# Will this change to a Trainium2 kernel pass its check?

The kernel runs 3 model parts in a row (tinyllama, hgrn, minicpm2) on the 8 cores of one Trainium2 chip. It is written with Tile and Bass and kept as a source tree under src/, which a build step joins into one file. The check builds it, runs it in the instruction-level simulator with the race detector on, and compares the outputs with a reference. The source before the change passes.

## The change

~~~diff
--- a/src/minicpm2/plan.py
+++ b/src/minicpm2/plan.py
@@ -28,9 +28,9 @@
 LOADS = [
     Load("k_past", "upA", "proj2B", _past("minicpm2_k_past")),
     Load("wq3", "gatesB", "qkv3", by_ktiles(KT, 320, 4, lambda ins: [(at, ins["minicpm2_w_" + x]) for at, x in ((0, "q"), (192, "k"), (256, "v"))])),
-    Load("v_past", "up2", "mix", _past("minicpm2_v_past")),
+    Load("v_past", "tail", "mix", _past("minicpm2_v_past")),
     Load("wp3", "tail", "proj3", rows_192("minicpm2_w_o_own")),
-    Load("wgu3", "tail", "up3", by_ktiles(KT, 960, 1, lambda ins: [(0, ins["minicpm2_w_gate"]), (480, ins["minicpm2_w_up"])])),
+    Load("wgu3", "qkv3", "up3", by_ktiles(KT, 960, 1, lambda ins: [(0, ins["minicpm2_w_gate"]), (480, ins["minicpm2_w_up"])])),
     Load("wd3", "qkv3", "up3", [([120, 4, 1536], _down)]),
 ]
 EXCHANGES = {
--- a/src/schedule.py
+++ b/src/schedule.py
@@ -16,7 +16,7 @@
     ("part1A", "y0gA", "y0g sums A"),
     ("zA", "part1B", "xg2A", "xg2 sums A", "y0gB", "y0g sums B"),
     ("zB", "xg2B", "xg2 sums B", "part2A", "part2T", "x3"),
-    ("y0A", "m", "part2D", "x4", "y0B", "y1A", "y1B", "y2"),
+    ("y0A", "y0B", "part2D", "m", "x4", "y1A", "y1B", "y2"),
 )
 ORDERED = {getattr(mybir.EngineType, e) for e in ("PE", "Activation", "DVE", "Pool", "SP")}
 ANY = tuple(range(7))
@@ -99,16 +99,14 @@
     down, projected = mlp2.down(cx, A, ANY), project2.run(cx, B, 6)
     some(up, 1)
     go(up)
-    cx.stream.hold(some(down, 1))
-    cx.stream.feed("v_past")
-    some(down, 5)
+    some(down, 6)
     some(projected, 1)
     cx.spare = (2, 3)
     some(turning, 4)
     go(projected, down, turning)
     tail, scale = mlp2.up(cx, TAIL, B, ANY, early=True), mlp2.row(cx, B)
     cx.stream.hold(some(tail, 1))
-    cx.stream.feed("wp3", "wgu3")
+    cx.stream.feed("v_past", "wp3")
     go(scale, tail, mlp2.down(cx, TAIL, ANY))
 def minicpm2(cx):
     body = (unit for stage in (mlp2.up(cx, BODY, B, (0, 1, 2)), mlp2.down(cx, BODY, (0, 1, 2))) for unit in stage)
@@ -118,18 +116,13 @@
     some(body, 1)
     asking = qkv3.run(cx)
     cx.stream.hold(some(asking, 1))
-    cx.stream.feed("wd3")
-    some(body, 1)
-    go(asking, finish1.store(cx, A, 6))
+    cx.stream.feed("wgu3", "wd3")
+    some(body, 2)
+    go(asking, finish1.store(cx, A, 6), finish1.store(cx, B, 5))
     scored = scores.run(cx)
     some(scored, 1)
-    some(body, 1)
-    go(scored)
-    go(mix.run(cx))
-    go(body, project3.run(cx))
-    go(finish2.reduce(cx, BODY, B, 2))
-    matmul.keep_warm(cx, 5120, 3)
-    up = mlp3.up(cx)
-    some(up, 1)
-    go(finish1.store(cx, B, 6), finish2.store(cx, A, 2), finish2.store(cx, B, 0), up, mlp3.down(cx), finish3.run(cx))
+    go(body, scored, mix.run(cx))
+    go(finish2.reduce(cx, BODY, B, 2), project3.run(cx), finish2.store(cx, A, 2), finish2.store(cx, B, 0))
+    matmul.keep_warm(cx, 7168, 3)
+    go(mlp3.up(cx), mlp3.down(cx), finish3.run(cx))
 
~~~

## Review

Nothing has been printed yet beyond the change itself, which edits src/minicpm2/plan.py and src/schedule.py. What do the whole of the scheduling functions and that tuple look like before the change?

~~~text
$ cat -n src/schedule.py | sed -n '1,80p'
1	from concourse import bass, mybir
2	from src.common import arena, consts, matmul, vectors
3	from src.common.chunks import A, B, BODY, TAIL
4	from src.common.ctx import BF16, F32, Ctx
5	from src.common.exchange import Exchange
6	from src.common.stream import Stream
7	from src.common.weave import run as go, some
8	from src.tinyllama import plan as p1, inputs, qkv as qkv1, attention, project as project1, mlp as mlp1, finish as finish1
9	from src.hgrn import plan as p2, gates, scan, project as project2, mlp as mlp2, finish as finish2
10	from src.minicpm2 import plan as p3, cache, qkv as qkv3, scores, mix, project as project3, mlp as mlp3, finish as finish3
11	LOADS = p1.LOADS + p2.LOADS + p3.LOADS
12	BUFFERS = consts.BUFFERS + p1.BUFFERS + p2.BUFFERS + p3.BUFFERS + [b for load in LOADS for b in load.buffers()]
13	EXCHANGES = p1.EXCHANGES | p2.EXCHANGES | p3.EXCHANGES
14	GROUPS = (
15	    ("mixA", "mixB", "xg1A", "xg1B", "xg1 sums A", "xg1 sums B"),
16	    ("part1A", "y0gA", "y0g sums A"),
17	    ("zA", "part1B", "xg2A", "xg2 sums A", "y0gB", "y0g sums B"),
18	    ("zB", "xg2B", "xg2 sums B", "part2A", "part2T", "x3"),
19	    ("y0A", "m", "part2D", "x4", "y0B", "y1A", "y1B", "y2"),
20	)
21	ORDERED = {getattr(mybir.EngineType, e) for e in ("PE", "Activation", "DVE", "Pool", "SP")}
22	ANY = tuple(range(7))
23	def run(tc, ins, outs):
24	    places = arena.solve(BUFFERS)
25	    with tc.tile_pool(name="arena", bufs=1) as sbuf, tc.psum_pool(name="banks", bufs=1) as psum:
26	        cx = Ctx(tc, dict(ins), outs, sbuf, psum, places)
27	        owned = bass.ds((cx.pid % 6) * 256, 256)
28	        for name in ("hgrn_w_o", "minicpm2_w_o"):
29	            cx.ins[name + "_own"] = cx.ins[name][:, owned]
30	        cx.stream = Stream(cx, LOADS)
31	        with tc.manual_schedule(engines=ORDERED):
32	            start(cx)
33	            hgrn(cx, tinyllama(cx))
34	            minicpm2(cx)
35	            cx.exchange.finish()
36	def start(cx):
37	    consts.warm(cx)
38	    consts.identity(cx, "ident", BF16)
39	    consts.identity(cx, "ident32", F32)
40	    inputs.load(cx)
41	    inputs.load_small(cx)
42	    vectors.load(cx)
43	    cx.stream.feed("wo1", "wgu1")
44	    cx.exchange = Exchange(cx, [[(name, EXCHANGES[name]) for name in group] for group in GROUPS])
45	def tinyllama(cx):
46	    qkv1.run(cx)
47	    consts.build(cx)
48	    attention.run(cx, {1: lambda: attention.send(cx, A), 2: lambda: attention.send(cx, B)})
49	    vectors.turn(cx)
50	    gates.prepare(cx)
51	    first, second = project1.run(cx, A, 0), project1.run(cx, B, 1)
52	    some(first, 1)
53	    some(second, 1)
54	    go(first, second)
55	    up, scale = mlp1.up_by_rows(cx, A), mlp1.row(cx, A)
56	    cx.stream.hold(some(up, 1))
57	    cx.stream.feed("wd1", "wg2", "wp2", "wgu2", "k_past")
58	    some(up, 6)
59	    some(scale, 1)
60	    some(up, 3)
61	    go(scale)
62	    some(up, 4)
63	    scale, down = mlp1.row(cx, B), mlp1.down(cx, A, ANY)
64	    some(scale, 1)
65	    go(up)
66	    up = mlp1.up(cx, B, early=True)
67	    some(up, 1)
68	    go(scale)
69	    some(up, 1)
70	    go(down)
71	    return up
72	def hgrn(cx, up):
73	    summed = finish1.reduce(cx, A, 6)
74	    some(up, 2)
75	    some(summed, 1)
76	    some(up, 1)
77	    go(summed)
78	    go(up)
79	    cx.stream.feed("wgu2_rest")
80	    p2.join_ends(cx)
~~~

The listing showed GROUPS where the last tuple puts m second and y0B fifth before the change. What is left of src/schedule.py, where does the old code place hold, feed and the finish units?

~~~text
$ cat -n src/schedule.py | sed -n '78,134p'
78	    go(up)
79	    cx.stream.feed("wgu2_rest")
80	    p2.join_ends(cx)
81	    go(gates.run(cx, A, (0, 1, 2, 3, 4)), scan.run(cx, A))
82	    down, projected = mlp1.down(cx, B, ANY), project2.run(cx, A, 6)
83	    go(down)
84	    turning = cache.turn(cx, lambda: cx.spare)
85	    cx.spare = (2, 3)
86	    some(turning, 6)
87	    go(projected)
88	    summed, up, scale = finish1.reduce(cx, B, 6), mlp2.up(cx, A, A, (0, 1, 4, 5), early=True), mlp2.row(cx, A)
89	    some(summed, 1)
90	    some(scale, 1)
91	    some(up, 1)
92	    go(summed, scale)
93	    some(up, 1)
94	    gated = gates.run(cx, B, (0, 1, 2, 3, 4))
95	    cx.stream.hold(some(gated, 1))
96	    cx.stream.feed("wd2", "wq3")
97	    go(gated, scan.run(cx, B))
98	    qkv3.prepare(cx)
99	    down, projected = mlp2.down(cx, A, ANY), project2.run(cx, B, 6)
100	    some(up, 1)
101	    go(up)
102	    cx.stream.hold(some(down, 1))
103	    cx.stream.feed("v_past")
104	    some(down, 5)
105	    some(projected, 1)
106	    cx.spare = (2, 3)
107	    some(turning, 4)
108	    go(projected, down, turning)
109	    tail, scale = mlp2.up(cx, TAIL, B, ANY, early=True), mlp2.row(cx, B)
110	    cx.stream.hold(some(tail, 1))
111	    cx.stream.feed("wp3", "wgu3")
112	    go(scale, tail, mlp2.down(cx, TAIL, ANY))
113	def minicpm2(cx):
114	    body = (unit for stage in (mlp2.up(cx, BODY, B, (0, 1, 2)), mlp2.down(cx, BODY, (0, 1, 2))) for unit in stage)
115	    go(finish2.reduce(cx, A, A, 6))
116	    some(body, 1)
117	    go(finish2.reduce(cx, TAIL, B, 6))
118	    some(body, 1)
119	    asking = qkv3.run(cx)
120	    cx.stream.hold(some(asking, 1))
121	    cx.stream.feed("wd3")
122	    some(body, 1)
123	    go(asking, finish1.store(cx, A, 6))
124	    scored = scores.run(cx)
125	    some(scored, 1)
126	    some(body, 1)
127	    go(scored)
128	    go(mix.run(cx))
129	    go(body, project3.run(cx))
130	    go(finish2.reduce(cx, BODY, B, 2))
131	    matmul.keep_warm(cx, 5120, 3)
132	    up = mlp3.up(cx)
133	    some(up, 1)
134	    go(finish1.store(cx, B, 6), finish2.store(cx, A, 2), finish2.store(cx, B, 0), up, mlp3.down(cx), finish3.run(cx))
~~~

Lines 78 to 134 showed body on banks 0, 1 and 2. How does src/common/ctx.py create tiles and PSUM banks?

~~~text
$ grep -rnE . src/common/ctx.py
1:from concourse import mybir
2:BF16, F32, I32 = mybir.dt.bfloat16, mybir.dt.float32, mybir.dt.int32
3:ALU, ACT = mybir.AluOpType, mybir.ActivationFunctionType
4:BANK = 2048
5:class Ctx:
6:    def __init__(self, tc, ins, outs, sbuf, psum, places):
7:        self.tc, self.nc, self.ins, self.outs = tc, tc.nc, ins, outs
8:        self.sbuf, self.psum, self.places = sbuf, psum, places
9:        self.live, self.turns = {}, {}
10:        self.pid = self.nc.sync.partition_id()
11:    def tile(self, name, shape, dtype, chunk=""):
12:        place = name + chunk if name + chunk in self.places else name
13:        offset, step, slots = self.places[place]
14:        turn = self.turns.get(place, 0)
15:        self.turns[place] = turn + 1
16:        size = 2 if dtype == BF16 else 4
17:        for n in shape[1:]:
18:            size *= n
19:        assert size <= step, f"{name}: {size} bytes in a buffer of {step}"
20:        t = self.sbuf.tile(list(shape), dtype, offset=offset + (turn % slots) * step, name=f"{name}{turn}")
21:        self.live[name + chunk] = t
22:        return t
23:    def __getitem__(self, name):
24:        return self.live[name]
25:    def bank(self, shape, dtype, ring):
26:        turn = self.turns.get(ring, 0)
27:        self.turns[ring] = turn + 1
28:        return self.psum.tile(list(shape), dtype, offset=ring[turn % len(ring)] * BANK, name=f"bank{ring[turn % len(ring)]}")
~~~

Line 7 of src/schedule.py imports run as go and some from src/common/weave.py. How do these two functions interleave the units of several generators, and in what order?

~~~text
$ grep -rnE . src/common/weave.py
1:def run(*stages):
2:    for stage in stages:
3:        for _ in stage:
4:            pass
5:def some(stage, units):
6:    out = None
7:    for _ in range(units):
8:        out = next(stage, None)
9:    return out
~~~

src/common/weave.py lines 1 to 4 run stages one after another. Where do the units of src/hgrn/mlp.py yield, write part2 and send, now that body runs earlier?

~~~text
$ cat -n src/hgrn/mlp.py | sed -n '1,32p'
1	from src.common import glu, matmul, norm
2	from src.common.chunks import within
3	from src.common.ctx import BF16, F32
4	from src.hgrn.config import D, KT, OWNERS
5	def row(cx, whole):
6	    return norm.gathered_row(cx, cx["sums_allxg2" + whole.name][:OWNERS], whole.groups, D, "row4", (7,), whole.name)
7	def up(cx, part, whole, ring, early=False):
8	    x = cx["xg2_all" + whole.name]
9	    tokens = within(part, whole)
10	    hid = cx.tile("hid2", [128, 4, part.n], BF16, part.name)
11	    ktiles = [(k, x[:, k // 2, (k % 2) * whole.n + tokens.start : (k % 2) * whole.n + tokens.stop]) for k in range(KT)]
12	    for i in range(4):
13	        ps = cx.bank([128, 2, part.n], F32, ring)
14	        for side, at in enumerate((i * 128, 512 + i * 128)):
15	            last = matmul.accumulate(cx, [(ps[:, side], lambda k, at=at: cx.stream.ktile("wgu2", k, "wgu2_rest")[:, at : at + 128])], ktiles)
16	        if early and i == 0:
17	            yield last
18	        glu.gated_pair(cx, ps[:], cx["row4" + whole.name][:, tokens], hid[:, i, :])
19	        yield
20	def down(cx, part, ring):
21	    nc, hid, n = cx.nc, cx["hid2" + part.name], part.n
22	    out = cx.tile("part2", [128, 8, 2, n], BF16)
23	    nc.gpsimd.memset(out[:, OWNERS:], 0.0)
24	    for s in range(OWNERS):
25	        ps = cx.bank([128, 2, n], F32, ring)
26	        for m in range(2):
27	            at = s * 256 + m * 128
28	            matmul.accumulate(cx, [(ps[:, m], lambda k, at=at: cx.stream.ktile("wd2", k)[:, at : at + 128])], [(k, hid[:, k, :]) for k in range(4)])
29	        (nc.scalar.copy if s % 2 else nc.vector.tensor_copy)(out[:, s], ps[:])
30	        yield
31	    recv = cx["recv2" + part.name]
32	    cx.exchange.send("part2" + part.name, [(recv[:], out[:].rearrange("p s m t -> p s (m t)"), "R p S f -> S p R f")], form="rearrange")
~~~

src/schedule.py lines 119 to 123 showed asking driven by one unit, then a load, then the rest. What units, tiles, banks and sends does src/minicpm2/qkv.py hold?

~~~text
$ cat -n src/minicpm2/qkv.py | sed -n '1,58p'
1	from src.common import norm, transpose, vectors
2	from src.common.ctx import ALU, BF16, F32
3	from src.minicpm2.config import D, GROUP, KT, OWNERS, ROWS, SEQS
4	def prepare(cx):
5	    nc = cx.nc
6	    a = cx.tile("angles3", [SEQS, 2, 32], BF16)
7	    for i, name in enumerate(("minicpm2_cos", "minicpm2_sin")):
8	        nc.scalar.dma_start(out=a[:, i, :], in_=cx.ins[name][0].partition_broadcast(SEQS))
9	    nc.gpsimd.memset(cx.tile("qz", [128, 940], BF16)[:], 0.0)
10	    for name, n in (("new_v", 64), ("p_new", ROWS)):
11	        nc.gpsimd.memset(cx.tile(name, [128, n], BF16)[:], 0.0)
12	    own = cx.tile("own3", [ROWS, SEQS], BF16)
13	    nc.gpsimd.memset(own[:], 1.0)
14	    for base, step in ((0, 1), (GROUP - 1, -1)):
15	        nc.gpsimd.affine_select(out=own[:], in_=own[:], compare_op=ALU.is_ge, fill=0.0, base=base, pattern=[[-GROUP * step, SEQS]], channel_multiplier=step)
16	def gained(cx, gathered, gain, name):
17	    h = cx.tile(name, [128, OWNERS, 2, SEQS], BF16)
18	    at = vectors.ROWS[gain]
19	    g = cx["vec"][:, at : at + KT].rearrange("p (c m) -> p c m", m=2).unsqueeze(3).to_broadcast([128, OWNERS, 2, SEQS])
20	    x = gathered[:, :OWNERS, 0:48].rearrange("p c (m t) -> p c m t", m=2)
21	    cx.nc.vector.tensor_tensor(out=h[:], in0=x, in1=g, op=ALU.mult)
22	    sums = norm.total(cx, gathered[0:SEQS, :OWNERS, 48:50].bitcast(F32))
23	    return h, norm.scale_columns(cx, sums[:], D)
24	def run(cx):
25	    nc = cx.nc
26	    h, scale = gained(cx, cx["x3_all"], "minicpm2_g_a", "h3")
27	    ps = cx.bank([SEQS, 320], F32, (0,))
28	    for k in range(KT):
29	        last = nc.tensor.matmul(ps[:], lhsT=h[:, k // 2, k % 2, :], rhs=cx.stream.ktile("wq3", k), start=k == 0, stop=k == KT - 1)
30	    yield last
31	    flat = cx.tile("flat3", [SEQS, 5, 2, 32], F32)
32	    nc.vector.tensor_scalar(out=flat[:], in0=ps[:].rearrange("t (h s e) -> t h s e", s=2, e=32), scalar1=scale[:], scalar2=None, op0=ALU.mult)
33	    nc.gpsimd.tensor_copy(cx["new_v"][:SEQS], flat[:, 4].rearrange("t s e -> t (s e)"))
34	    turned = _rotate(cx, flat)
35	    yield
36	    _place(cx, turned)
37	def _rotate(cx, flat):
38	    nc, a = cx.nc, cx["angles3"]
39	    cos, sin = (a[:, i, :].unsqueeze(1).to_broadcast([SEQS, 8, 32]) for i in range(2))
40	    out = cx.tile("turned3", [SEQS, 4, 2, 32], BF16)
41	    heads = flat[:, 0:4].rearrange("t h s e -> t (h s) e")
42	    straight, crossed = cx.tile("rot3", [SEQS, 4, 2, 32], F32), cx.tile("rot3", [SEQS, 4, 2, 32], F32)
43	    nc.vector.tensor_tensor(out=straight[:].rearrange("t h s e -> t (h s) e"), in0=heads, in1=cos, op=ALU.mult)
44	    nc.vector.tensor_tensor(out=crossed[:].rearrange("t h s e -> t (h s) e"), in0=heads, in1=sin, op=ALU.mult)
45	    nc.vector.tensor_tensor(out=out[:, :, 0], in0=straight[:, :, 0], in1=crossed[:, :, 1], op=ALU.subtract)
46	    nc.vector.tensor_tensor(out=out[:, :, 1], in0=straight[:, :, 1], in1=crossed[:, :, 0], op=ALU.add)
47	    return out
48	def _place(cx, turned):
49	    nc, kT, qz = cx.nc, cx["kT3"], cx["qz"]
50	    ps = cx.bank([64, 4, SEQS], BF16, (1,))
51	    for n in range(4):
52	        transpose.to_bank(cx, ps[:, n, :], [(0, turned[:, n].rearrange("t s e -> t (s e)"))])
53	    for two in range(2):
54	        rows = slice(two * 64, two * 64 + 64)
55	        to = qz[rows, two * 3 : two * 3 + 936].rearrange("p (j r) -> p j r", r=78)[:, :, 0:3]
56	        src = ps[:, 0:3, two::2].rearrange("p g j -> p j g")
57	        nc.vector.tensor_scalar(out=to, in0=src, scalar1=0.125, scalar2=None, op0=ALU.mult)
58	        nc.vector.tensor_copy(kT[rows, :, 640], ps[:, 3, two::2])
~~~

The files showed asking holding bank 0 from src/minicpm2/qkv.py line 27 until its read at line 32, while the change puts the fourth unit of mlp2.up, on ring (0, 1, 2), in between. Does the first unit of src/minicpm2/scores.py leave reads of its bank for go(body, scored), where mlp2.down takes ring (0, 1, 2)?

~~~text
$ cat -n src/minicpm2/scores.py | sed -n '1,13p'
1	from src.common import softmax
2	from src.common.ctx import BF16, F32
3	from src.minicpm2.config import PAIRS, ROWS
4	def run(cx):
5	    nc, kT, qz = cx.nc, cx["kT3"], cx["qz"]
6	    ps = cx.bank([ROWS, 1024], F32, (2,))
7	    for lo, hi in ((0, 512), (512, 641)):
8	        for j in range(PAIRS):
9	            nc.tensor.matmul(ps[:, lo:hi], lhsT=qz[:, 72 * j : 72 * j + 72], rhs=kT[:, j, lo:hi], start=j == 0, stop=j == PAIRS - 1)
10	    yield
11	    p = cx.tile("p3", [ROWS, 642], BF16)
12	    softmax.normalise(cx, p[:, 0:641], softmax.exponents(cx, ps[:, 0:641], p[:, 0:641]))
13	    yield
~~~

Lines 6, 10 and 12 of src/minicpm2/scores.py show the bank of unit one read in unit two, with body between them in the change. The two bank overlaps now depend on how Tile treats a tile placed on an address of an older tile that is read later in emission order. Where do the pages in docs/ speak of the release of a tile, of explicit offset placement, and of deadlock?

~~~text
$ grep -rnE 'offset=|releas|deadlock|overlap' docs
(library or docs, not printed)
~~~

The grep pointed to docs/trainium-docs/programming-models/02-tile.md lines 48 to 54 on tiles placed by offset. What follows there if a later tile covers the bytes of an older one that is read afterwards?

~~~text
$ cat -n docs/trainium-docs/programming-models/02-tile.md | sed -n '26,86p'
(library or docs, not printed)
~~~

02-tile.md line 48 showed that the first write of a tile placed by offset waits for the last use of any tile that was written there before it. Which engine runs each step of src/common/glu.py, which mlp2.up calls between the bank write and the read by asking?

~~~text
$ grep -rnE . src/common/glu.py
1:from src.common.ctx import ACT, ALU, BF16, F32
2:def silu_scaled(cx, ps, scale, out):
3:    nc, (rows, n) = cx.nc, ps.shape
4:    pre = cx.tile("pre", [128, n], F32)
5:    nc.vector.tensor_tensor(out=pre[:rows], in0=ps, in1=scale, op=ALU.mult)
6:    nc.scalar.activation(out=out, in_=pre[:rows], func=ACT.Silu)
7:def gated_pair(cx, ps, scale, out):
8:    nc, n = cx.nc, ps.shape[2]
9:    pre, side = cx.tile("pre", [128, 2, n], F32), cx.tile("side", [128, n], BF16)
10:    nc.vector.tensor_tensor(out=pre[:], in0=ps, in1=scale.unsqueeze(1).to_broadcast([128, 2, n]), op=ALU.mult)
11:    nc.scalar.activation(out=side[:], in_=pre[:, 0], func=ACT.Silu)
12:    nc.vector.tensor_tensor(out=out, in0=side[:], in1=pre[:, 1], op=ALU.mult)
13:def gated_split(cx, ps, scale, out):
14:    nc, n = cx.nc, ps.shape[1]
15:    pre, lift, side = cx.tile("pre", [64, n], F32), cx.tile("lift", [64, n], BF16), cx.tile("side", [64, n], BF16)
16:    nc.vector.tensor_tensor(out=pre[:], in0=ps[0:64], in1=scale[0:64], op=ALU.mult)
17:    nc.scalar.activation(out=side[:], in_=pre[:], func=ACT.Silu)
18:    nc.vector.tensor_tensor(out=lift[:], in0=ps[64:128], in1=scale[64:128], op=ALU.mult)
19:    nc.vector.tensor_tensor(out=out, in0=side[:], in1=lift[:], op=ALU.mult)
~~~

02-tile.md line 48 makes the first write of a bank wait for the last use of its older tile. On which engine do the exponents in src/common/softmax.py read the bank of scores?

~~~text
$ grep -rnE . src/common/softmax.py
1:from concourse import mybir
2:from src.common.ctx import ACT, ALU, F32
3:def exponents(cx, scores, weights):
4:    nc, n = cx.nc, scores.shape[0]
5:    low = cx.tile("tiny", [n, 1], F32)
6:    nc.vector.reduce_max(out=low[:], in_=scores, axis=mybir.AxisListType.X, negate=True)
7:    total = cx.tile("tiny", [n, 1], F32)
8:    nc.scalar.activation(out=weights, in_=scores, func=ACT.Exp, bias=low[:], accum_out=total[:])
9:    return total
10:def normalise(cx, weights, total, engine=None):
11:    nc = cx.nc
12:    inverse = cx.tile("tiny", [total.shape[0], 1], F32)
13:    nc.vector.reciprocal(inverse[:], total[:])
14:    (engine or nc.vector).tensor_scalar(out=weights, in0=weights, scalar1=inverse[:], scalar2=None, op0=ALU.mult)
~~~

02-tile.md lines 48 and 62 speak of waits and of a stopped compile. Where does that page say how manual_schedule keeps the emission order of an engine, given the ORDERED set of src/schedule.py line 21?

~~~text
$ grep -rnE manual_schedule docs/trainium-docs/programming-models/02-tile.md
(library or docs, not printed)
~~~

glu.py line 10 and softmax.py lines 6 and 8 read on vector and scalar; 02-tile.md lines 62 and 184 give a compile stop and a fixed order, each listed engine kept in written order. Does the check stop on the two PSUM cycles of banks 0 and 2?

## Verdict

1. The change draws body units 3 and 4 between the two halves of qkv3.run, and all of mlp2.down between the two halves of scores.run. The old schedule drew one unit in each gap and ran down after mix.
2. The tuple (0, 1, 2) is written in src/schedule.py at line 114 alone, so mlp2.up takes banks 0, 1, 2, 0 (src/hgrn/mlp.py line 13). Unit 4 takes bank 0, while src/minicpm2/qkv.py line 27 holds it until the vector read at line 32.
3. The first write of a tile placed by offset waits for the last use of any tile that was written there before it (02-tile.md line 48), and inside the manual_schedule region each listed engine keeps its written order (line 184). Unit 4's matmuls wait for the vector read at qkv.py line 32; that read stands on vector behind glu.py line 10 of unit 4, which waits for those matmuls. This is a cycle.
4. The second cycle: down's s=1 has turn 5, so bank 2, held by scores.py line 6. Its matmuls wait for Exp (softmax.py line 8), which stands on scalar behind the s=1 copy (hgrn/mlp.py line 29).
5. The arena's new layout and bank 5 stay open, weighed below the cycles.

Forecast: deadlock.

## The check

~~~text
tile_stack_tinyllama_hgrn_minicpm2.py: 41 modules, 1381 lines
E   concourse.bass_interp.DeadlockException: Deadlock detected!
E   Tile bank0_3182 (needed by I-3183, InstMatmult from src/common/matmul.py:7) is waiting for a slot of tag 'offset=0 bytes=2048 bufs=1 align_bytes=32' of pool 'banks' (bufs=1); all of that tag's slots are held by bank0_3062.
E   If the tiles on a line above must be live at the same time, raise bufs= for their tag or give some of them another tag.
E   If tiles on the same bytes must be live at the same time, give one of them other bytes, for example with offset= or a larger ring window.
Core 0 deadlocked waiting for tile slot bank0_3182 (space=PSUM, bytes=262144, tag=Some("offset=0 bytes=2048 bufs=1 align_bytes=32_banks_98")) in I-3183
(cores stuck: [0]; every core's waits and its program are in check.log)
1 failed
~~~

## Finding the cause

The message names bank0_3182, waiting for the slot held by bank0_3062, for a matmul of src/common/matmul.py line 7, as the bank 0 cycle would. Curing that leaves other orders: which stages and slots does src/common/consts.py give y_own, tiny, pre and side?

~~~text
$ grep -rnE . src/common/consts.py
1:from src.common.ctx import ALU, BF16, F32
2:from src.common.timeline import FIRST, LAST
3:MASKED = -(2.0**100)
4:BUFFERS = [
5:    ("ident", 256, FIRST, LAST),
6:    ("ident32", 512, FIRST, LAST),
7:    ("ones32", 512, FIRST, LAST),
8:    ("ones", 2, FIRST, LAST),
9:    ("warm", 1024, FIRST, LAST),
10:    ("turn", 256, FIRST, "attn"),
11:    ("mask", 256, FIRST, "attn"),
12:    ("vec_rows", 256, FIRST, "proj"),
13:    ("vec", 34 * 4, FIRST, LAST),
14:    ("tiny", 32, FIRST, LAST, 40),
15:    ("sums", 768, "proj", "proj3", 3),
16:    ("sums_all", 768, FIRST, "proj3", 4),
17:    ("pre", 1536, "upA", "proj3", 2),
18:    ("side", 384, "upA", "proj3", 2),
19:    ("lift", 384, "upA", "proj3", 2),
20:    ("sq", 768, "proj", "tail", 2),
21:    ("y_own", 1024, "up2", LAST, 2),
22:]
23:def _diagonal(nc, t, value, base, columns):
24:    nc.gpsimd.affine_select(out=t, in_=t, compare_op=ALU.not_equal, fill=value, base=base, pattern=[[-1, columns]], channel_multiplier=1)
25:def identity(cx, name, dtype):
26:    t = cx.tile(name, [128, 128], dtype)
27:    cx.nc.gpsimd.memset(t[:], 0.0)
28:    _diagonal(cx.nc, t[:], 1.0, 0, 128)
29:def warm(cx):
30:    cx.nc.vector.memset(cx.tile("warm", [128, 512], BF16)[:], 0.0)
31:def build(cx):
32:    nc = cx.nc
33:    nc.vector.memset(cx.tile("ones32", [128, 128], F32)[:], 1.0)
34:    nc.vector.memset(cx.tile("ones", [128, 1], BF16)[:], 1.0)
35:    t = cx.tile("turn", [128, 128], BF16)
36:    nc.gpsimd.memset(t[:], 0.0)
37:    for block in range(4):
38:        up = block % 2 == 0
39:        _diagonal(nc, t[:, block * 32 : block * 32 + 32], -1.0 if up else 1.0, -32 * block + (-32 if up else 32), 32)
40:    nc.vector.memset(cx.tile("ones_row", [1, 192], BF16)[:], 1.0)
(43 lines in all)
~~~

consts.py lines 14 to 21 give tiny 40 slots, pre and side 2 slots up to proj3, y_own 2 slots from up2 on, in stages wide enough for the new places. Which instructions and source lines does check.log tie to bank0_3062 and to the matmul I-3183?

~~~text
$ grep -rnE 'bank0_3062|bank0_3182|I-3183|qkv.py:3|glu.py:10' check.log
2:Core 0, ins I-3184, InstMatmult from src/common/matmul.py:7 deadlocked waiting for instruction I-3183, InstMatmult from src/common/matmul.py:7 to start in instruction I-3184
36:Core 0, ins I-3209, InstTensorTensor from src/common/glu.py:10 deadlocked waiting for instruction I-3206, InstMatmult from src/common/matmul.py:7 to complete in instruction I-3209
37:Core 0, ins I-3209, InstTensorTensor from src/common/glu.py:10 deadlocked waiting for instruction I-3194, InstMatmult from src/common/matmul.py:7 to complete in instruction I-3209
38:Core 0, ins I-3210, InstActivation from src/common/glu.py:11 deadlocked waiting for instruction I-3209, InstTensorTensor from src/common/glu.py:10 to complete in instruction I-3210
40:Core 0, ins I-3211, InstTensorTensor from src/common/glu.py:12 deadlocked waiting for instruction I-3209, InstTensorTensor from src/common/glu.py:10 to complete in instruction I-3211
41:Core 0, ins I-3213, InstTensorScalarPtr from src/minicpm2/qkv.py:32 deadlocked waiting for instruction I-3211, InstTensorTensor from src/common/glu.py:12 to start in instruction I-3213
42:Core 0, ins I-3214, InstTensorCopy from src/minicpm2/qkv.py:33 deadlocked waiting for instruction I-3213, InstTensorScalarPtr from src/minicpm2/qkv.py:32 to complete in instruction I-3214
43:Core 0, ins I-3218, InstTensorTensor from src/minicpm2/qkv.py:43 deadlocked waiting for instruction I-3213, InstTensorScalarPtr from src/minicpm2/qkv.py:32 to complete in instruction I-3218
44:Core 0, ins I-3219, InstTensorTensor from src/minicpm2/qkv.py:44 deadlocked waiting for instruction I-3213, InstTensorScalarPtr from src/minicpm2/qkv.py:32 to complete in instruction I-3219
104:Core 0, ins I-3240, BassTileSwitchBlock from src/common/exchange.py:64 deadlocked waiting for instruction I-3214, InstTensorCopy from src/minicpm2/qkv.py:33 to start in instruction I-3240
592:Core 0, ins I-3941, InstMatmult from src/common/matmul.py:7 deadlocked waiting for instruction I-3183, InstMatmult from src/common/matmul.py:7 to start in instruction I-3941
594:Core 0, ins I-3942, InstMatmult from src/common/matmul.py:7 deadlocked waiting for instruction I-3183, InstMatmult from src/common/matmul.py:7 to start in instruction I-3942
596:Core 0, ins I-3943, InstMatmult from src/common/matmul.py:7 deadlocked waiting for instruction I-3183, InstMatmult from src/common/matmul.py:7 to start in instruction I-3943
599:Core 0, ins I-3944, InstMatmult from src/common/matmul.py:7 deadlocked waiting for instruction I-3183, InstMatmult from src/common/matmul.py:7 to start in instruction I-3944
602:Core 0, ins I-3945, InstMatmult from src/common/matmul.py:7 deadlocked waiting for instruction I-3183, InstMatmult from src/common/matmul.py:7 to start in instruction I-3945
605:Core 0, ins I-3946, InstMatmult from src/common/matmul.py:7 deadlocked waiting for instruction I-3183, InstMatmult from src/common/matmul.py:7 to start in instruction I-3946
[cut]
~~~

consts.py lines 14 to 21 leave the m tiles to other files. Which banks and tiles does src/minicpm2/mix.py use, and does it hold a bank over a yield, if it follows body and the second unit of scores?

~~~text
$ cat -n src/minicpm2/mix.py | sed -n '1,39p'
1	from src.common import transpose
2	from src.common.ctx import ALU, BF16, F32
3	from src.minicpm2.config import BLOCKS, ROWS, SEQS
4	from src.minicpm2.plan import past
5	def run(cx):
6	    nc, p, new_v = cx.nc, cx["p3"], cx["new_v"]
7	    ps = cx.bank([128, BLOCKS, ROWS], BF16, (4,))
8	    for k in range(BLOCKS):
9	        transpose.to_bank(cx, ps[:, k, :], [(0, p[:, k * 128 : k * 128 + 128])])
10	    spread = cx.tile("spread3", [ROWS, SEQS], BF16)
11	    nc.vector.tensor_tensor(out=spread[:], in0=cx["own3"][:], in1=p[:, 640:641].to_broadcast([ROWS, SEQS]), op=ALU.mult)
12	    new = cx.bank([SEQS, ROWS], BF16, (5,))
13	    transpose.to_bank(cx, new, [(0, spread[:])])
14	    pT, p_new = cx.tile("pT3", [128, BLOCKS, ROWS], BF16), cx["p_new"]
15	    nc.vector.tensor_copy(pT[:], ps[:])
16	    nc.scalar.copy(p_new[:SEQS], new[:])
17	    yield
18	    out = cx.bank([128, 6, 64], F32, (6,))
19	    nc.vector.memset(out[:], 0.0)
20	    for q in range(6):
21	        for k in range(BLOCKS + 1):
22	            for i in range(4):
23	                b = 4 * q + i
24	                weights, values = (pT[:, k], past(cx, "v_past", b, k)) if k < BLOCKS else (p_new, new_v[:])
25	                nc.tensor.matmul(out[32 * i : 32 * i + 3, q, :], lhsT=weights[:, 3 * b : 3 * b + 3], rhs=values, start=k == 0, stop=k == BLOCKS)
26	    yield
27	    _send(cx, out)
28	def _send(cx, out):
29	    nc = cx.nc
30	    m4 = cx.tile("m4", [128, 6, 64], BF16)
31	    nc.vector.tensor_copy(m4[:], out[:])
32	    ps = cx.bank([64, 6, 128], BF16, (0,))
33	    for q in range(6):
34	        transpose.to_bank(cx, ps[:, q, :], [(0, m4[:, q, :])])
35	    mA, mB = cx.tile("mA", [128, SEQS], BF16), cx.tile("mB", [64, SEQS], BF16)
36	    for g, to in enumerate((mA[0:64], mA[64:128], mB[:])):
37	        src = ps[:].rearrange("p q (i r) -> p q i r", r=32)[:, :, :, g]
38	        nc.vector.tensor_copy(to.rearrange("p (q i) -> p q i", i=4), src)
39	    cx.exchange.send_192("m", cx["m_full"], cx["m_half"], mA[:], mB[:])
~~~

Which banks, tiles and matrices does src/minicpm2/project.py use between finish2.reduce and the two finish2.store units of the change?

~~~text
$ cat -n src/minicpm2/project.py | sed -n '1,22p'
1	from src.common import matmul, norm
2	from src.common.ctx import ACT, ALU, BF16, F32
3	from src.common.chunks import TAIL
4	from src.hgrn.project import ktiles
5	from src.minicpm2.config import DEPTH, SEQS
6	def run(cx):
7	    nc, y = cx.nc, cx["y1"]
8	    banks = [cx.bank([128, SEQS], F32, (1 + m,)) for m in range(2)]
9	    targets = [(banks[m][:], lambda k, m=m: cx.stream.ktile("wp3", k)[:, m * 128 : m * 128 + 128]) for m in range(2)]
10	    for target in targets:
11	        matmul.accumulate(cx, [target], ktiles(cx["m_full"], cx["m_half"]))
12	    yield
13	    xn, x4 = cx.tile("xn3", [128, 2, SEQS], F32), cx.tile("x4", [128, 50], BF16)
14	    nc.gpsimd.memset(x4[:], 0.0)
15	    sq = cx.tile("sq3", [128, 2, SEQS], BF16)
16	    for m in range(2):
17	        nc.vector.scalar_tensor_tensor(out=xn[:, m, :], in0=banks[m][:], scalar=DEPTH, in1=y[:, m, TAIL.lo : TAIL.lo + TAIL.n], op0=ALU.mult, op1=ALU.add)
18	        nc.vector.tensor_copy(x4[:, m * 24 : m * 24 + 24], xn[:, m, :])
19	        nc.scalar.activation(out=sq[:, m, :], in_=xn[:, m, :], func=ACT.Square)
20	    norm.square_sums(cx, sq[:], 1, x4[0:SEQS, 48:50].bitcast(F32), (3,))
21	    cx.exchange.send_words("x4", cx["x4_all"], x4)
22	    yield
~~~

Which banks does src/minicpm2/mlp.py hold over its yields, now that mlp3.up runs in one piece after keep_warm?

~~~text
$ cat -n src/minicpm2/mlp.py | sed -n '1,29p'
1	from src.common import transpose
2	from src.common.ctx import ACT, ALU, BF16, F32
3	from src.minicpm2.config import DEPTH, HIDDEN, KT, SEQS
4	from src.minicpm2.qkv import gained
5	def up(cx):
6	    nc = cx.nc
7	    h, scale = gained(cx, cx["x4_all"], "minicpm2_g_m", "h4")
8	    gate, lift = (cx.bank([SEQS, HIDDEN], F32, (n,)) for n in (4, 5))
9	    for k in range(KT):
10	        for ps, at in ((gate, 0), (lift, HIDDEN)):
11	            nc.tensor.matmul(ps[:], lhsT=h[:, k // 2, k % 2, :], rhs=cx.stream.ktile("wgu3", k)[:, at : at + HIDDEN], start=k == 0, stop=k == KT - 1)
12	        yield
13	    side, hid = cx.tile("side3", [SEQS, HIDDEN], BF16), cx.tile("hid3", [SEQS, HIDDEN], BF16)
14	    nc.scalar.activation(out=side[:], in_=gate[:], func=ACT.Silu, scale=scale[:])
15	    nc.vector.scalar_tensor_tensor(out=hid[:], in0=lift[:], scalar=scale[:], in1=side[:], op0=ALU.mult, op1=ALU.mult)
16	    ps = cx.bank([120, 4, SEQS], BF16, (6,))
17	    for k in range(4):
18	        transpose.to_bank(cx, ps[:, k, :], [(0, hid[:, k * 120 : k * 120 + 120])])
19	    nc.vector.tensor_copy(cx.tile("hidT3", [120, 4, SEQS], BF16)[:], ps[:])
20	    yield
21	def down(cx):
22	    nc, hid = cx.nc, cx["hidT3"]
23	    ps = cx.bank([128, 384], F32, (0,))
24	    nc.vector.memset(ps[:], 0.0)
25	    for i in range(4):
26	        for k in range(4):
27	            nc.tensor.matmul(ps[32 * i : 32 * i + SEQS, :], lhsT=hid[:, k, :], rhs=cx.stream.ktile("wd3", k)[:, i * 384 : i * 384 + 384], start=k == 0, stop=k == 3)
28	    nc.scalar.mul(cx.tile("part3", [128, 384], BF16)[:], ps[:], DEPTH)
29	    yield
~~~

src/common/stream.py line 35 passes done= to tile_critical on a ring of 4 semaphores, and the change feeds the loads in the same order as before. What does lib/concourse/tile.py say of done= and of earlier sections on the same semaphore?

~~~text
$ grep -rnE 'done=|`done`' lib/concourse/tile.py
(nothing)
~~~

check.log lines 36 to 41 showed glu.py line 10 ahead of qkv.py line 32 on one cycle. The files showed no bank of mix held before go; the grep for done= in lib/concourse/tile.py gave nothing, so the load semaphores stay open. Does putting body's fourth unit and down after the reads of both banks cure the deadlock?

The message names bank0_3182, wanted by a matmul of matmul.py line 7, while bank0_3062 holds bank 0. The changed line some(body, 2) draws body's units 3 and 4 between the halves of qkv3.run; unit 4 returns to bank 0 on ring (0, 1, 2). check.log lines 36 to 41 show glu.py line 10 waiting for matmuls, and qkv.py line 32, which reads bank 0, waiting behind glu.py line 12. The changed line go(body, scored, mix.run(cx)) brings a second such cycle: turn 5 of the ring is down's s=1 on bank 2, whose scalar copy (hgrn/mlp.py line 29) stands ahead of Exp (softmax.py line 8), the last reader of scores' bank. The patch puts unit 4 after asking, and down after scored.

~~~diff
--- a/src/schedule.py
+++ b/src/schedule.py
@@ -117,11 +117,12 @@
     asking = qkv3.run(cx)
     cx.stream.hold(some(asking, 1))
     cx.stream.feed("wgu3", "wd3")
-    some(body, 2)
+    some(body, 1)
     go(asking, finish1.store(cx, A, 6), finish1.store(cx, B, 5))
     scored = scores.run(cx)
     some(scored, 1)
-    go(body, scored, mix.run(cx))
+    some(body, 1)
+    go(scored, body, mix.run(cx))
     go(finish2.reduce(cx, BODY, B, 2), project3.run(cx), finish2.store(cx, A, 2), finish2.store(cx, B, 0))
     matmul.keep_warm(cx, 7168, 3)
     go(mlp3.up(cx), mlp3.down(cx), finish3.run(cx))
~~~

The build likely gets past both bank waits: bank 0 is read before unit 4 writes it, and bank 2 before down writes it. Sends stay in GROUPS order with part2D before m. The check likely passes; a fault left over would most likely be in the moved stores or loads.

~~~text
tile_stack_tinyllama_hgrn_minicpm2.py: 41 modules, 1382 lines
Relative error of output 0 in the simulator: 4.647e-03
Relative error of output 1 in the simulator: 6.338e-03
Relative error of output 2 in the simulator: 6.594e-03
1 passed
~~~

The fix was run again with one part left out at a time (lines of the changed kernel):
- src/schedule.py:120: needed; without it: E   concourse.bass_interp.DeadlockException: Deadlock detected!
- src/schedule.py:124: needed; without it: E   concourse.bass_interp.DeadlockException: Deadlock detected!

## Why

The change drew body's fourth mlp2.up unit between the matmuls of qkv3.run and their read. On ring (0, 1, 2) that unit returns to bank 0, which qkv.py line 29 fills and line 32 reads. The deadlock message has bank0_3182 waiting for the slot held by bank0_3062; in check.log glu.py line 10 waits for matmuls and qkv.py line 32 waits behind glu.py line 12. By the source, drawing mlp2.down before scores' second unit opens a like cycle on bank 2. With both edits the check passed; with either part left out, src/schedule.py line 120 or 124, it deadlocked, and those printed results name no bank. In these runs, body units drawn between another tile's matmuls and its later read failed when they included one on that tile's bank, and held when they used other banks.

Read before the verdict: src/schedule.py:1-80, src/schedule.py:78-134, src/hgrn/mlp.py:1-32, src/minicpm2/qkv.py:1-58, src/minicpm2/scores.py:1-13, docs/trainium-docs/programming-models/02-tile.md:26-86.
